# Will this change to a Trainium2 kernel pass its check?

The kernel runs 3 model parts in a row (gptneo, difft, gpt2xl) on the 8 cores of one Trainium2 chip. It is written with Tile and Bass and kept as a source tree under src/, which a build step joins into one file. The check builds it, runs it in the instruction-level simulator with the race detector on, and compares the outputs with a reference. The source before the change passes.

## The change

~~~diff
--- a/src/common/stream.py
+++ b/src/common/stream.py
@@ -7,7 +7,7 @@
         self.behind = None
     def gate(self, arrival):
         self.behind = arrival
-    def load(self, tile, pieces, queues=None):
+    def load(self, tile, pieces, queues=None, flying=None):
         tc, sem = self.ctx.tc, self.sems[self.next % RING]
         self.next += 1
         with tc.tile_critical(name=f"load_{self.next}", done={(sem, 16 * len(pieces)): [tile[:]]}):
@@ -15,6 +15,8 @@
                 self.ctx.nc.sync.wait_ge(*self.behind)
                 self.behind = None
             for n, (out, in_) in enumerate(pieces):
+                if flying and n >= flying:
+                    self.ctx.nc.sync.wait_ge(sem, 16 * (n + 1 - flying))
                 (queues[n % len(queues)] if queues else self.ctx.nc.sync).dma_start(out=out, in_=in_).then_inc(sem, 16)
 def _strips(cols, strip):
     width = cols.stop - cols.start
--- a/src/gpt2xl/load.py
+++ b/src/gpt2xl/load.py
@@ -28,13 +28,13 @@
     ctx.nc.sync.dma_start(out=mask[:], in_=table[ctx.mine(1, 1), :, :].rearrange("r p o -> p (r o)"))
 def _past(ctx, tile, name, b):
     src = ctx.ins[name][b : b + STAGE, ctx.mine(3, 4), :, :]
-    ctx.stream.load(tile, [(tile[:, :, h, :], src[:, h, :, :].rearrange("b s e -> s b e")) for h in range(4)])
+    ctx.stream.load(tile, [(tile[:, :, h, :], src[:, h, :, :].rearrange("b s e -> s b e")) for h in range(4)], flying=1)
 def raw_keys(ctx):
     ctx.x_raw = []
     for b in range(0, B, STAGE):
         raw = ctx.arena.piece("x.kv", b * 512, [128, 4, RUN * 64], BF16)
         src, n = ctx.ins["gpt2xl_k_past"][b : b + STAGE, ctx.mine(3, 4), :, :], PAST // RUN
-        ctx.stream.load(raw, [(raw[j * n : (j + 1) * n, :, :], src[j, :, :, :].rearrange("h (n r) e -> n h (r e)", r=RUN)) for j in range(STAGE)])
+        ctx.stream.load(raw, [(raw[j * n : (j + 1) * n, :, :], src[j, :, :, :].rearrange("h (n r) e -> n h (r e)", r=RUN)) for j in range(STAGE)], flying=3)
         ctx.x_raw.append(raw)
 def keys(ctx):
     kT = ctx.arena.new("x.kT", [128, 2, B, PITCH], BF16)
~~~

## Review

No result has been seen yet. The change adds waits on the sync queue between the pieces of one load in src/common/stream.py. What does the whole of that file do with its semaphores, its ring and its queues?

~~~text
$ cat -n src/common/stream.py | sed -n '1,70p'
1	from src.common.types import size_of
2	RING = 16
3	STRIP, WIDE = 512, 2048
4	class Stream:
5	    def __init__(self, ctx):
6	        self.ctx, self.sems, self.next = ctx, [ctx.tc.alloc_semaphore(f"stream_{i}") for i in range(RING)], 0
7	        self.behind = None
8	    def gate(self, arrival):
9	        self.behind = arrival
10	    def load(self, tile, pieces, queues=None):
11	        tc, sem = self.ctx.tc, self.sems[self.next % RING]
12	        self.next += 1
13	        with tc.tile_critical(name=f"load_{self.next}", done={(sem, 16 * len(pieces)): [tile[:]]}):
14	            if self.behind:
15	                self.ctx.nc.sync.wait_ge(*self.behind)
16	                self.behind = None
17	            for n, (out, in_) in enumerate(pieces):
18	                (queues[n % len(queues)] if queues else self.ctx.nc.sync).dma_start(out=out, in_=in_).then_inc(sem, 16)
19	def _strips(cols, strip):
20	    width = cols.stop - cols.start
21	    n = next(n for n in range(-(-width // strip), width + 1) if width % n == 0)
22	    step = width // n
23	    return [(slice(cols.start + i * step, cols.start + (i + 1) * step), slice(i * step, (i + 1) * step)) for i in range(n)]
24	class Panels:
25	    def __init__(self, ctx, name, rows, cols, per, dtype, part=128):
26	        self.per, self.rows, self.part, self.cols = per, rows, part, cols
27	        blocks = -(-rows // part)
28	        at, self.tiles = 0, []
29	        for first in range(0, blocks, per):
30	            n = min(per, blocks - first)
31	            self.tiles.append(ctx.arena.piece(name, at, [part, n, cols], dtype))
32	            at += n * cols * size_of(dtype)
33	    def __call__(self, k):
34	        return self.tiles[k // self.per][0 : min(self.part, self.rows - k * self.part), k % self.per, :]
35	    def load(self, stream, sources, strip=STRIP):
36	        for _ in self.loads(stream, sources, strip):
37	            pass
38	    def loads(self, stream, sources, strip=STRIP):
39	        p = self.part
40	        for t, tile in enumerate(self.tiles):
41	            r0, pieces = t * self.per * p, []
42	            full = min(self.per, (self.rows - r0) // p)
43	            rest = min(self.rows, r0 + self.per * p) - r0 - full * p
44	            for cols, src in sources:
45	                for out, in_ in _strips(cols, strip):
46	                    if full:
47	                        pieces.append((tile[:, 0:full, out], src[r0 : r0 + full * p, in_].rearrange("(k p) e -> p k e", p=p)))
48	                    if rest:
49	                        pieces.append((tile[0:rest, full, out], src[r0 + full * p : r0 + full * p + rest, in_]))
50	            stream.load(tile, pieces)
51	            yield True
~~~

Stream.load uses a ring of 16 semaphores, declares done at 16 per piece, and issues pieces on nc.sync unless queues are given. Hazards opened: a mid-load wait at flying=3 that any of several outstanding DMA increments may meet, stale counts if a ring semaphore is reused, and a blocked sync queue. How are the callers defined in src/gpt2xl/load.py?

~~~text
$ cat -n src/gpt2xl/load.py | sed -n '1,75p'
1	import numpy as np
2	from src.common.evac import evac
3	from src.common.stream import Panels
4	from src.common.types import BF16, F32
5	from src.common.vectors import Columns
6	from src.gpt2xl.config import B, D, HID, PAST, PITCH, QKV, RUN, STAGE
7	def weights1(ctx):
8	    ins, w = ctx.ins, {}
9	    ctx.xw = w
10	    w["qkv"] = Panels(ctx, "x.wqkv", D, 3 * QKV, 7, BF16)
11	    w["qkv"].load(ctx.stream, [(slice(j * QKV, (j + 1) * QKV), ins[f"gpt2xl_w_{n}"][:, ctx.mine(192, QKV)]) for j, n in enumerate(("q", "k", "v"))])
12	def weights2(ctx):
13	    w = ctx.xw
14	    w["up"] = Panels(ctx, "x.wup", D, HID, 7, BF16)
15	    w["up"].load(ctx.stream, [(slice(0, HID), ctx.ins["gpt2xl_w_up"])])
16	def weights3(ctx):
17	    w = ctx.xw
18	    w["dn"] = Panels(ctx, "x.wdn", HID, D, 4, BF16)
19	    w["dn"].load(ctx.stream, [(slice(0, D), ctx.ins["gpt2xl_w_down"])])
20	def small(ctx):
21	    ins = ctx.ins
22	    own = [(n, ins[f"gpt2xl_{n}"][ctx.mine(192, QKV)]) for n in ("b_q", "b_k", "b_v")]
23	    ctx.x = Columns(ctx, "x.cols", own + [(n, ins[f"gpt2xl_{n}"]) for n in ("g_a", "b_a", "b_o", "g_m", "b_m", "b_down", "b_up")], ctx.nc.sync)
24	    counts = np.ones((8, 128, 1), np.float32)
25	    counts[0:7, 64:128] = 0.0
26	    table = ctx.nc.inline_tensor(counts, name="head_counts")
27	    mask = ctx.arena.new("x.mask", [128, 1], F32)
28	    ctx.nc.sync.dma_start(out=mask[:], in_=table[ctx.mine(1, 1), :, :].rearrange("r p o -> p (r o)"))
29	def _past(ctx, tile, name, b):
30	    src = ctx.ins[name][b : b + STAGE, ctx.mine(3, 4), :, :]
31	    ctx.stream.load(tile, [(tile[:, :, h, :], src[:, h, :, :].rearrange("b s e -> s b e")) for h in range(4)])
32	def raw_keys(ctx):
33	    ctx.x_raw = []
34	    for b in range(0, B, STAGE):
35	        raw = ctx.arena.piece("x.kv", b * 512, [128, 4, RUN * 64], BF16)
36	        src, n = ctx.ins["gpt2xl_k_past"][b : b + STAGE, ctx.mine(3, 4), :, :], PAST // RUN
37	        ctx.stream.load(raw, [(raw[j * n : (j + 1) * n, :, :], src[j, :, :, :].rearrange("h (n r) e -> n h (r e)", r=RUN)) for j in range(STAGE)])
38	        ctx.x_raw.append(raw)
39	def keys(ctx):
40	    kT = ctx.arena.new("x.kT", [128, 2, B, PITCH], BF16)
41	    for n, raw in enumerate(ctx.x_raw):
42	        for pair in range(2):
43	            bank = ctx.tp().rearrange("p (r c) -> p r c", r=RUN)
44	            for half in range(2):
45	                for r in range(RUN):
46	                    ctx.nc.tensor.transpose(bank[64 * half : 64 * half + 64, r, :], raw[:, 2 * pair + half, r * 64 : (r + 1) * 64], ctx.arena["c.ident"][:], tile_position=(0, 64 * half))
47	            out = kT[:, pair, n * STAGE : (n + 1) * STAGE, 0:PAST].rearrange("p b (n r) -> p b n r", r=RUN)
48	            evac(ctx, out, bank.rearrange("p r (b n) -> p b n r", b=STAGE), on="act")
49	        yield True
50	def weights_o(ctx):
51	    w, ins = ctx.xw, ctx.ins
52	    w["o"] = Panels(ctx, "x.wo", QKV, D, 2, BF16)
53	    w["o"].load(ctx.stream, [(slice(0, D), ins["gpt2xl_w_o"][ctx.mine(192, QKV), :])])
54	def values(ctx):
55	    ctx.xv = []
56	    for b in range(0, B, STAGE):
57	        ctx.xv.append(ctx.arena.again("x.kv", b * 512, [128, STAGE, 4, 64], BF16))
58	        _past(ctx, ctx.xv[-1], "gpt2xl_v_past", b)
~~~

Stream.load and its ring of 16 are known from src/common/stream.py lines 2 to 18; the value of STAGE was not shown there. Which lines of src/ set STAGE, RUN and PAST, and which lines call raw_keys, _past, stream.load or gate?

~~~text
$ grep -rnE 'STAGE|RUN\b|\bPAST\b|raw_keys|_past\(|stream\.load|\.gate\(|Stream\(' src
src/gptneo/load.py:10:    ctx.stream.load(own, [(own[g * 16 : g * 16 + 16, :], x[g, ctx.mine(1, 1), :, :].rearrange("r i d -> (r i) d")) for g in range(5)], (ctx.nc.sync, ctx.nc.scalar))
src/schedule.py:17:    c.stream.gate(c.ex["g.h0.a"].exchange.got[1])
src/schedule.py:20:    c.stream.gate(c.ex["g.h0.b"].exchange.got[1])
src/schedule.py:35:    c.stream.gate(c.ex["g.h1.a"].exchange.got[1])
src/schedule.py:40:    c.stream.gate(c.ex["g.h1.b"].exchange.got[1])
src/schedule.py:45:    c.stream.gate(c.ex["d.h0.a"].exchange.got[0])
src/schedule.py:50:    x_load.raw_keys(c)
src/schedule.py:55:    c.stream.gate(c.ex["d.h0.b"].exchange.got[1])
src/schedule.py:70:    c.stream.gate(c.ex["d.h1.b"].exchange.got[1])
src/common/ctx.py:18:        self.stream, self.mesh = Stream(self), Mesh(self)
src/common/stream.py:50:            stream.load(tile, pieces)
src/gpt2xl/config.py:1:B, D, E, PAST, HID, QKV = 48, 1600, 64, 128, 800, 256
src/gpt2xl/config.py:4:KEYS, PITCH = PAST + 1, PAST + 2
src/gpt2xl/config.py:6:STAGE, RUN = 8, 8
src/gpt2xl/attn.py:5:from src.gpt2xl.config import B, GROUP, KEYS, PAST, STAGE
src/gpt2xl/attn.py:21:        nc.vector.tensor_scalar_mul(out=new[0 : 2 * B, :], in0=e[:, PAST:KEYS], scalar1=inv)
src/gpt2xl/attn.py:26:        evac(ctx, pT[:], turn(ctx, [e[:, 0:PAST]], 2 * B, 128)[:, 0, :])
src/gpt2xl/attn.py:35:            nc.tensor.matmul(mix[:, 2 * b : 2 * b + 2], lhsT=ctx.xv[b // STAGE][:, b % STAGE, 2 * pair : 2 * pair + 2, :].rearrange("p h e -> p (h e)"),
src/gpt2xl/load.py:6:from src.gpt2xl.config import B, D, HID, PAST, PITCH, QKV, RUN, STAGE
src/gpt2xl/load.py:29:def _past(ctx, tile, name, b):
src/gpt2xl/load.py:30:    src = ctx.ins[name][b : b + STAGE, ctx.mine(3, 4), :, :]
src/gpt2xl/load.py:31:    ctx.stream.load(tile, [(tile[:, :, h, :], src[:, h, :, :].rearrange("b s e -> s b e")) for h in range(4)])
src/gpt2xl/load.py:32:def raw_keys(ctx):
src/gpt2xl/load.py:34:    for b in range(0, B, STAGE):
src/gpt2xl/load.py:35:        raw = ctx.arena.piece("x.kv", b * 512, [128, 4, RUN * 64], BF16)
src/gpt2xl/load.py:36:        src, n = ctx.ins["gpt2xl_k_past"][b : b + STAGE, ctx.mine(3, 4), :, :], PAST // RUN
src/gpt2xl/load.py:37:        ctx.stream.load(raw, [(raw[j * n : (j + 1) * n, :, :], src[j, :, :, :].rearrange("h (n r) e -> n h (r e)", r=RUN)) for j in range(STAGE)])
src/gpt2xl/load.py:43:            bank = ctx.tp().rearrange("p (r c) -> p r c", r=RUN)
src/gpt2xl/load.py:45:                for r in range(RUN):
src/gpt2xl/load.py:47:            out = kT[:, pair, n * STAGE : (n + 1) * STAGE, 0:PAST].rearrange("p b (n r) -> p b n r", r=RUN)
src/gpt2xl/load.py:48:            evac(ctx, out, bank.rearrange("p r (b n) -> p b n r", b=STAGE), on="act")
src/gpt2xl/load.py:56:    for b in range(0, B, STAGE):
src/gpt2xl/load.py:57:        ctx.xv.append(ctx.arena.again("x.kv", b * 512, [128, STAGE, 4, 64], BF16))
src/gpt2xl/load.py:58:        _past(ctx, ctx.xv[-1], "gpt2xl_v_past", b)
src/gpt2xl/qkv.py:5:from src.gpt2xl.config import B, D, EPS, GROUP, KD, OWN, OWNERS, PAST, QKV, SCALE, ZPITCH
src/gpt2xl/qkv.py:38:            evac(ctx, kT[:, pair, :, PAST], bank, bias=bias, on="act")
~~~

STAGE and RUN are 8, so each raw_keys load has 8 pieces and, at flying=3, waits at n=3 to 7 for 16 up to 80 with up to three transfers outstanding; _past has 4 pieces. Which lines of the libraries name the semaphore race or its detector?

~~~text
$ grep -rnE '[Ss]emaphore.{0,40}race|race.{0,60}sem|[Rr]ace ?[Dd]etect|semaphore_race|SemaphoreRace' lib/concourse
(library or docs, not printed)
~~~

Which pages under docs/ speak of semaphore races, of transfers in flight on one semaphore, or of waiting on a partial count?

~~~text
$ grep -rnE '[Rr]ace|in flight|in-flight|partial|out of order|out-of-order' docs
(library or docs, not printed)
~~~

Where does src/ use wait_ge, then_inc, alloc_semaphore or a semaphore clear, so that other waits of the same shape or other writers of the ring semaphores become visible?

~~~text
$ grep -rnE 'wait_ge|then_inc|alloc_semaphore|sem_clear|clear|done=|tile_critical' src
src/common/rank0.py:14:    arrived = mesh.ctx.tc.alloc_semaphore(f"rank0_{name}", fresh=True)
src/common/rank0.py:15:    local = mesh.ctx.tc.alloc_semaphore(f"rank0_sent_{name}")
src/common/stream.py:6:        self.ctx, self.sems, self.next = ctx, [ctx.tc.alloc_semaphore(f"stream_{i}") for i in range(RING)], 0
src/common/stream.py:13:        with tc.tile_critical(name=f"load_{self.next}", done={(sem, 16 * len(pieces)): [tile[:]]}):
src/common/stream.py:15:                self.ctx.nc.sync.wait_ge(*self.behind)
src/common/stream.py:18:                (queues[n % len(queues)] if queues else self.ctx.nc.sync).dma_start(out=out, in_=in_).then_inc(sem, 16)
src/common/exchange.py:8:        self.ready = ctx.tc.alloc_semaphore(f"ready_{name}", fresh=True)
src/common/exchange.py:16:        arrived = mesh.ctx.tc.alloc_semaphore(f"got_{self.name}_{piece}", fresh=True)
src/common/exchange.py:21:                mesh.ctx.nc.gpsimd.wait_ge(self.ready, self.all_ready)
src/common/exchange.py:38:        self.signals, self.signalled = 0, ctx.tc.alloc_semaphore("signalled")
src/common/exchange.py:39:        self.ring = [ctx.tc.alloc_semaphore(f"step_{i}") for i in range(STEPS)]
src/common/exchange.py:40:        self.sent, self.counts, self.sends = [ctx.tc.alloc_semaphore(f"sent_{i}") for i in range(SENDS)], [0] * SENDS, 0
src/common/exchange.py:53:        with self.ctx.tc.tile_critical(name=name, done={(step, 1): tensors}):
src/common/exchange.py:55:            self.ctx.nc.gpsimd.nop().then_inc(step, 1)
src/common/exchange.py:58:        with self.ctx.tc.tile_critical(name=f"wait_{name}", done={(step, 1): [tensor]}):
src/common/exchange.py:60:            engine.wait_ge(sem, count).then_inc(step, 1)
src/common/exchange.py:71:            self.ctx.nc.gpsimd.wait_ge(self.signalled, self.signals)
~~~

The docs search pointed to docs/SKILL.md line 168 and from there to the Tile page on critical sections and completion semaphores. Are a section's done counts and its inner waits relative to earlier uses of a semaphore, and does Tile rebase or clear it?

~~~text
$ grep -rnE '[Cc]ritical section|done=|rebas|relative to|SemaphoreRace|semaphore race|lower value|wait_ge' docs/trainium-docs/programming-models/02-tile.md
(library or docs, not printed)
~~~

lib/concourse/race_detector.pyi line 42 names a SemaphoreRace class, and src/ has a wait_ge in src/common/stream.py and src/common/exchange.py. Which docs lines state when a wait on a semaphore that several DMAs raise counts as a semaphore race?

~~~text
$ grep -rnE 'SemaphoreRace|[Ss]emaphore race|all of the increments|which increments|in any order|same queue.*order|intermediate|DMAs? .*(complete|finish).*order' docs
(library or docs, not printed)
~~~

Those results pointed to docs/trainium-docs/engines/05-dma-engines.md line 152, which says that with two DMAs in flight on one semaphore, early engine completions of the second can let a wait for the first pass too soon, and to the Tile page, by which Tile raises a constant wait_ge in a done= section on a listed semaphore by the count that the semaphore already had when the section began. What exactly is required of overlapping DMAs around lines 128 to 165?

~~~text
$ cat -n docs/trainium-docs/engines/05-dma-engines.md | sed -n '128,165p'
(library or docs, not printed)
~~~

The search in docs/trainium-docs/programming-models/02-tile.md pointed to lines 116 to 165. What does Tile do with waits in a done= body?

~~~text
$ cat -n docs/trainium-docs/programming-models/02-tile.md | sed -n '116,175p'
(library or docs, not printed)
~~~

docs/trainium-docs/engines/05-dma-engines.md line 152 says that when two flying transfers share one semaphore, the wait for the first can be met early by the later one; for a semaphore listed in done=, Tile adds the entry count to the body's own wait_ge. The lines did not show the SemaphoreRace rule itself. Does the check report the flying=3 wait, which up to three outstanding transfers can feed?

## Verdict

1. The change puts wait_ge(sem, 16*(n+1-flying)) before later pieces in Stream.load. Before, src/common/stream.py line 18 issued pieces without such a wait, and the declared value was the full total.
2. Entry counts: for sections with done=, 02-tile.md line 147 counts values from the section's entry, and by line 157 Tile raises a wait_ge of the body on a listed semaphore by the count that it already had when the section began, and holds an increment back while the section before still has counts outstanding (line 174 excepts increments from other cores). Stream.load lists its ring semaphore in done=, so reuse of the ring is covered.
3. Deadlock: each new wait needs earlier increments of its own section, on pieces already issued on nc.sync. The grep shows stream semaphores used in stream.py alone. No cycle was found.
4. Memory: tile, bytes and done value in src/gpt2xl/load.py lines 29 to 38 stay the same.
5. flying=1: before piece n, all n issued pieces total 16*n, the value awaited, so one set of increments meets it.
6. flying=3: STAGE is 8. At n=3, three transfers can supply 48, and the wait asks for 16; up to n=7, 112 against 80. 05-dma-engines.md lines 147 to 152 say engines finish independently, and later completions may fill the count. Different increments can meet this wait.
7. The heaviest risk is step 6. The detector's exact rule, and whether order on one queue excuses the wait, was not seen, so it stays open; a semaphore race is likely.

Forecast: semaphore race.

## The check

~~~text
tile_stack_gptneo_difft_gpt2xl.py: 39 modules, 1443 lines
E   concourse.bass_interp.WorkerRaceCondition: Worker process crashed during simulation: 1 (exit code 1), 2 (exit code 1), 3 (exit code 1), 4 (exit code 1), 5 (exit code 1), 6 (exit code 1), 7 (exit code 1), 8 (exit code 1)
E   Worker 1 raised bass_rust.SemaphoreRace: SP (I-14678) waits for semaphore $108 stream_7 >= 32, which can be met by SP (I-3058) (incremented it to 32) and also by SP (I-3060) (incremented it to 64): on hardware the wait may pass after either.
E   (The other workers' errors are in this exception's `raised`, and on stderr.)
1 failed
~~~

## Finding the cause

The check reports a SemaphoreRace on SP: stream_7 >= 32 can be met by I-3058, to 32, and by I-3060, to 64. Which instructions and source lines does check.log name for this wait and these increments on the workers?

~~~text
$ grep -rnE 'SemaphoreRace|I-14678|I-3058|I-3060|stream_|stream\.py|load\.py' check.log
29:bass_rust.SemaphoreRace: SP (I-14678) waits for semaphore $108 stream_7 >= 32, which can be met by SP (I-3058) (incremented it to 32) and also by SP (I-3060) (incremented it to 64): on hardware the wait may pass after either.
43:bass_rust.SemaphoreRace: SP (I-14678) waits for semaphore $108 stream_7 >= 32, which can be met by SP (I-3058) (incremented it to 32) and also by SP (I-3060) (incremented it to 64): on hardware the wait may pass after either.
57:bass_rust.SemaphoreRace: SP (I-14678) waits for semaphore $108 stream_7 >= 32, which can be met by SP (I-3058) (incremented it to 32) and also by SP (I-3060) (incremented it to 64): on hardware the wait may pass after either.
71:bass_rust.SemaphoreRace: SP (I-14678) waits for semaphore $108 stream_7 >= 32, which can be met by SP (I-3058) (incremented it to 32) and also by SP (I-3060) (incremented it to 64): on hardware the wait may pass after either.
85:bass_rust.SemaphoreRace: SP (I-14678) waits for semaphore $108 stream_7 >= 32, which can be met by SP (I-3058) (incremented it to 32) and also by SP (I-3060) (incremented it to 64): on hardware the wait may pass after either.
99:bass_rust.SemaphoreRace: SP (I-14678) waits for semaphore $108 stream_7 >= 32, which can be met by SP (I-3058) (incremented it to 32) and also by SP (I-3060) (incremented it to 64): on hardware the wait may pass after either.
113:bass_rust.SemaphoreRace: SP (I-14678) waits for semaphore $108 stream_7 >= 32, which can be met by SP (I-3058) (incremented it to 32) and also by SP (I-3060) (incremented it to 64): on hardware the wait may pass after either.
127:bass_rust.SemaphoreRace: SP (I-14678) waits for semaphore $108 stream_7 >= 32, which can be met by SP (I-3058) (incremented it to 32) and also by SP (I-3060) (incremented it to 64): on hardware the wait may pass after either.
142:E   Worker 1 raised bass_rust.SemaphoreRace: SP (I-14678) waits for semaphore $108 stream_7 >= 32, which can be met by SP (I-3058) (incremented it to 32) and also by SP (I-3060) (incremented it to 64): on hardware the wait may pass after either.
~~~

The message gives counts 32 and 64, which could be the wait at n=3 after a count of 16 at entry. Which loads in src/ go through Panels or stream.load before raw_keys, to judge the count at entry?

~~~text
$ grep -rnE 'Panels\(|\.loads?\(|stream\.load|self\.next' src
src/gptneo/load.py:10:    ctx.stream.load(own, [(own[g * 16 : g * 16 + 16, :], x[g, ctx.mine(1, 1), :, :].rearrange("r i d -> (r i) d")) for g in range(5)], (ctx.nc.sync, ctx.nc.scalar))
src/gptneo/load.py:12:    w = ctx.gw[name] = Panels(ctx, f"g.w{name}", rows, cols, per, BF16)
src/gptneo/load.py:13:    yield from w.loads(ctx.stream, [(slice(0, cols), ctx.ins[src])], strip)
src/common/stream.py:6:        self.ctx, self.sems, self.next = ctx, [ctx.tc.alloc_semaphore(f"stream_{i}") for i in range(RING)], 0
src/common/stream.py:11:        tc, sem = self.ctx.tc, self.sems[self.next % RING]
src/common/stream.py:12:        self.next += 1
src/common/stream.py:13:        with tc.tile_critical(name=f"load_{self.next}", done={(sem, 16 * len(pieces)): [tile[:]]}):
src/common/stream.py:38:        for _ in self.loads(stream, sources, strip):
src/common/stream.py:52:            stream.load(tile, pieces)
src/difft/load.py:9:    w["qkv"] = Panels(ctx, "d.wqkv", D, 3 * VE, 6, BF16)
src/difft/load.py:10:    w["qkv"].load(ctx.stream, [(slice(j * VE, (j + 1) * VE), ins[f"difft_w_{n}"]) for j, n in enumerate(("q", "k", "v"))])
src/difft/load.py:11:    w["o"] = Panels(ctx, "d.wo", VE, D, 2, BF16, part=E)
src/difft/load.py:12:    w["o"].load(ctx.stream, [(slice(0, D), ins["difft_w_o"])])
src/difft/load.py:15:    w["gu"] = Panels(ctx, "d.wgu", D, 2 * HID, 4, BF16)
src/difft/load.py:16:    w["gu"].load(ctx.stream, [(slice(0, HID), ins["difft_w_mgate"]), (slice(HID, 2 * HID), ins["difft_w_mup"])], WIDE)
src/difft/load.py:17:    w["dn"] = Panels(ctx, "d.wdn", HID, D, 4, BF16)
src/difft/load.py:18:    w["dn"].load(ctx.stream, [(slice(0, D), ins["difft_w_mdown"])], WIDE)
src/gpt2xl/load.py:10:    w["qkv"] = Panels(ctx, "x.wqkv", D, 3 * QKV, 7, BF16)
src/gpt2xl/load.py:11:    w["qkv"].load(ctx.stream, [(slice(j * QKV, (j + 1) * QKV), ins[f"gpt2xl_w_{n}"][:, ctx.mine(192, QKV)]) for j, n in enumerate(("q", "k", "v"))])
src/gpt2xl/load.py:14:    w["up"] = Panels(ctx, "x.wup", D, HID, 7, BF16)
src/gpt2xl/load.py:15:    w["up"].load(ctx.stream, [(slice(0, HID), ctx.ins["gpt2xl_w_up"])])
src/gpt2xl/load.py:18:    w["dn"] = Panels(ctx, "x.wdn", HID, D, 4, BF16)
src/gpt2xl/load.py:19:    w["dn"].load(ctx.stream, [(slice(0, D), ctx.ins["gpt2xl_w_down"])])
src/gpt2xl/load.py:31:    ctx.stream.load(tile, [(tile[:, :, h, :], src[:, h, :, :].rearrange("b s e -> s b e")) for h in range(4)], flying=1)
src/gpt2xl/load.py:37:        ctx.stream.load(raw, [(raw[j * n : (j + 1) * n, :, :], src[j, :, :, :].rearrange("h (n r) e -> n h (r e)", r=RUN)) for j in range(STAGE)], flying=3)
src/gpt2xl/load.py:52:    w["o"] = Panels(ctx, "x.wo", QKV, D, 2, BF16)
src/gpt2xl/load.py:53:    w["o"].load(ctx.stream, [(slice(0, D), ins["gpt2xl_w_o"][ctx.mine(192, QKV), :])])
~~~

The lines found in check.log repeat the same message and name no line of src/; whether stream_7 stood at 16 at entry is not shown by these lines. What exact lines does Stream.load now hold, for a patch on them?

~~~text
$ cat -n src/common/stream.py | sed -n '1,24p'
1	from src.common.types import size_of
2	RING = 16
3	STRIP, WIDE = 512, 2048
4	class Stream:
5	    def __init__(self, ctx):
6	        self.ctx, self.sems, self.next = ctx, [ctx.tc.alloc_semaphore(f"stream_{i}") for i in range(RING)], 0
7	        self.behind = None
8	    def gate(self, arrival):
9	        self.behind = arrival
10	    def load(self, tile, pieces, queues=None, flying=None):
11	        tc, sem = self.ctx.tc, self.sems[self.next % RING]
12	        self.next += 1
13	        with tc.tile_critical(name=f"load_{self.next}", done={(sem, 16 * len(pieces)): [tile[:]]}):
14	            if self.behind:
15	                self.ctx.nc.sync.wait_ge(*self.behind)
16	                self.behind = None
17	            for n, (out, in_) in enumerate(pieces):
18	                if flying and n >= flying:
19	                    self.ctx.nc.sync.wait_ge(sem, 16 * (n + 1 - flying))
20	                (queues[n % len(queues)] if queues else self.ctx.nc.sync).dma_start(out=out, in_=in_).then_inc(sem, 16)
21	def _strips(cols, strip):
22	    width = cols.stop - cols.start
23	    n = next(n for n in range(-(-width // strip), width + 1) if width % n == 0)
24	    step = width // n
~~~

src/common/stream.py lines 10 to 20 show that one ring semaphore counts all pieces of a load, and at flying=3 lines 18 and 19 wait for less than the load has already issued on it. Does one ring semaphore for each piece in flight make every such wait reachable by a single increment while three pieces still fly?

The message names an SP wait for stream_7 >= 32 that I-3058, raising it to 32, and I-3060, raising it to 64, can both meet. The change added lines 18 and 19 of src/common/stream.py and flying=3 at line 37 of src/gpt2xl/load.py. All pieces of a load raise one semaphore by 16. With three pieces in flight, the wait asks for the first one's count while the other two raise the same semaphore, so increments from three transfers can make it up. The counts 32 and 64 fit the wait at n=3 with 16 at entry: 16+16 and 16+48. That entry count is likely, not shown. At flying=1 the wait equals the total issued in the section, so the values load is likely not at fault.

~~~diff
--- a/src/common/stream.py
+++ b/src/common/stream.py
@@ -8,15 +8,17 @@
     def gate(self, arrival):
         self.behind = arrival
     def load(self, tile, pieces, queues=None, flying=None):
-        tc, sem = self.ctx.tc, self.sems[self.next % RING]
-        self.next += 1
-        with tc.tile_critical(name=f"load_{self.next}", done={(sem, 16 * len(pieces)): [tile[:]]}):
+        tc, lanes = self.ctx.tc, flying or 1
+        sems = [self.sems[(self.next + i) % RING] for i in range(lanes)]
+        self.next += lanes
+        with tc.tile_critical(name=f"load_{self.next}", done={(s, 16 * len(pieces[i::lanes])): [tile[:]] for i, s in enumerate(sems)}):
             if self.behind:
                 self.ctx.nc.sync.wait_ge(*self.behind)
                 self.behind = None
             for n, (out, in_) in enumerate(pieces):
+                sem = sems[n % lanes]
                 if flying and n >= flying:
-                    self.ctx.nc.sync.wait_ge(sem, 16 * (n + 1 - flying))
+                    self.ctx.nc.sync.wait_ge(sem, 16 * (n // lanes))
                 (queues[n % len(queues)] if queues else self.ctx.nc.sync).dma_start(out=out, in_=in_).then_inc(sem, 16)
 def _strips(cols, strip):
     width = cols.stop - cols.start
~~~

The build likely succeeds and the SemaphoreRace goes away, since each lane semaphore has one piece in flight when its wait is reached. The check likely passes. The remaining risk is the quicker reuse of the ring, where raw_keys now takes 6*3=18 of 16 semaphores, or a timing or order effect at the build.

~~~text
tile_stack_gptneo_difft_gpt2xl.py: 39 modules, 1445 lines
Relative error of output 0 in the simulator: 4.757e-03
Relative error of output 1 in the simulator: 6.747e-03
Relative error of output 2 in the simulator: 8.115e-03
1 passed
~~~

The fix was run again with one part left out at a time (lines of the changed kernel):
- src/common/stream.py:11: needed; without it: E   NameError: name 'sems' is not defined
- src/common/stream.py:18: needed; without it: E   NameError: name 'sem' is not defined
- src/common/stream.py:19: needed; without it: E   concourse.bass_interp.DeadlockException: Deadlock detected!

## Why

All pieces of a load in src/common/stream.py raised one ring semaphore by 16 each. The change made nc.sync wait, ahead of later pieces, for 16*(n+1-flying). At flying=3, set in raw_keys (src/gpt2xl/load.py), that is less than the load has already issued, so later pieces in flight can fill the count too. The check raised SemaphoreRace: stream_7 >= 32 could be met by I-3058, at 32, or by I-3060, at 64; which load or piece this was is not shown. The patch kept flying=3 but used three ring semaphores for such a load, and each wait asked for all that the load had issued on its semaphore; the check passed.

In these runs, a wait inside a load for less than it had issued on that ring semaphore failed.

Read before the verdict: src/common/stream.py:1-70, src/gpt2xl/load.py:1-75, docs/trainium-docs/engines/05-dma-engines.md:128-165, docs/trainium-docs/programming-models/02-tile.md:116-175.
